# Will this change to a Trainium2 kernel pass its check?

The kernel runs 3 model parts in a row (bertb, ebf, cerebras) on the 8 cores of one Trainium2 chip. It is written with Tile and Bass and kept as a source tree under src/, which a build step joins into one file. The check builds it, runs it in the instruction-level simulator with the race detector on, and compares the outputs with a reference. The source before the change passes.

## The change

~~~diff
--- a/src/common/stream.py
+++ b/src/common/stream.py
@@ -8,6 +8,7 @@
     halves: list
     done: int
     third: tuple = ()
+    offset: int = 0
 def by_chunks(source, k):
     rows = slice(None)
     return [((rows, slice(0, k)), source[:, 0:k]), ((rows, slice(k, None)), source[:, k:])]
@@ -19,11 +20,15 @@
     after: int
     third: tuple
 def place(arena, units):
-    out = {}
+    out, ring = {}, []
     for u, unit in enumerate(units):
         assert len(unit.halves) == 2, unit.name
-        t = arena.place(unit.name, unit.shape, BF16, BASE + u % N_SLOT * SLOT)
-        out[unit.name] = Placed(unit.name, t, u, unit.halves, units[u - N_SLOT].done if u >= N_SLOT else 0, unit.third)
+        after = 0
+        if not unit.offset:
+            after = ring[-N_SLOT].done if len(ring) >= N_SLOT else 0
+            ring.append(unit)
+        offset = unit.offset or BASE + (len(ring) - 1) % N_SLOT * SLOT
+        out[unit.name] = Placed(unit.name, arena.place(unit.name, unit.shape, BF16, offset), u, unit.halves, after, unit.third)
     return out
 def load(nc, s, units):
     for p in units:
--- a/src/ebf/attend.py
+++ b/src/ebf/attend.py
@@ -68,7 +68,7 @@
     tables.load(k, tables.LOG_EXP)
     k.nc.scalar.wait_ge(k.s.pool, n.pool)
     exponential(k, n, 0)
-def emit(k, n):
+def emit(k, n, diagonals):
     nc, s, att, t = k.nc, k.s, k.s.att, k.t
     for h in range(HEADS):
         if h + 1 < HEADS:
@@ -78,11 +78,11 @@
         if h == 0:
             nc.tensor.wait_ge(s.dve, n.dve - 9)
         elif h == 1:
-            conv.taps(k, n.pe, n.dve, 0, 7)
+            conv.taps(k, n.pe, n.dve, diagonals[0], 0, 7)
         elif h == 3:
-            conv.taps(k, n.pe + 2, n.dve + 1, 1, 7)
+            conv.taps(k, n.pe + 2, n.dve + 1, diagonals[1], 1, 7)
         elif h == 5:
-            conv.taps(k, n.pe + 3, n.dve + 2, 2, 7)
+            conv.taps(k, n.pe + 3, n.dve + 2, diagonals[2], 2, 7)
         elif h == 7:
             conv.project(k, n.pe + 4, n.dve + 3, 0, 7)
         turn(k, n, h)
--- a/src/ebf/conv.py
+++ b/src/ebf/conv.py
@@ -3,9 +3,10 @@
 from src.common.types import ALU
 from src.common.vec import column
 from src.ebf.config import MID, NEAR, TAPS
-def taps(k, pe, dve, g, bank):
+def taps(k, pe, dve, pool, g, bank):
     nc, s, t = k.nc, k.s, k.t
     nc.tensor.wait_ge(s.dve, dve)
+    nc.tensor.wait_ge(s.pool, pool)
     for c in range(4 * g, 4 * g + 4):
         u = t["uT"][:, c, :].rearrange("p (g q) -> p g q", g=3)
         op = accumulate(nc, k.arena.bank(bank, 128, MID, MID * (c % 4)), [(t["dg7"][:, c, j, :], u[:, :, j : j + NEAR]) for j in range(TAPS)])
--- a/src/ebf/plan.py
+++ b/src/ebf/plan.py
@@ -68,11 +68,11 @@
         window = lambda q: bass.AP(pbpad, pid * -32 + (736 - 256 * (2 - q) + 6 * b * PB), [[1, 40], [PB, 6], [1, D]])
         parts = [(slice(40 * q, 40 * q + 40), window(q)) for q in range(3)]
         return Unit(f"ebf_bias{b}", [LOC, 6, D], parts[0:2], PE_ATTEND + 2 + 4 * b, parts[2])
-    part = lambda b, done: Unit(f"ebf_in{b}", [128, 6, D], by_chunks(w("in", D * b, D * b + D), 3), PE_GATE + done)
+    part = lambda b, done, offset=0: Unit(f"ebf_in{b}", [128, 6, D], by_chunks(w("in", D * b, D * b + D), 3), PE_GATE + done, (), offset)
     out = [
-        Unit("ebf_k", [128, 6, D], by_chunks(w("k", 0, D), 3), PE_KEYS + 7),
-        Unit("ebf_v", [128, 6, D], by_chunks(w("v", 0, D), 3), PE_GATE),
-        part(2, 6), part(3, 12), bias(0), part(0, 19), part(1, 26),
+        Unit("ebf_k", [128, 6, D], by_chunks(w("k", 0, D), 3), PE_KEYS + 7, (), A.DIAG),
+        Unit("ebf_v", [128, 6, D], by_chunks(w("v", 0, D), 3), PE_GATE, (), A.DIAG + A.SLOT),
+        part(2, 6, A.DIAG + 2 * A.SLOT), part(3, 12), bias(0), part(0, 19), part(1, 26),
         Unit("ebf_q", [128, 6, D], by_chunks(w("q", 0, D), 3), PE_SCALE),
         bias(1),
     ]
--- a/src/ebf/taps.py
+++ b/src/ebf/taps.py
@@ -1,17 +1,22 @@
 from src.common.types import ALU
 from src.common.vec import column
 from src.ebf.config import LOC, OWN, own
-def gate(k, n):
+from src.ebf.plan import PE_GATE
+def gate(k, n, lo, hi):
+    k.nc.gpsimd.wait_ge(k.s.pe, PE_GATE + 6)
+    k.nc.gpsimd.wait_ge(k.s.pool, n.pool)
+    diagonals(k, "dg7", column("ebf_taps"), 7, lo, hi)
+    return n._replace(pool=n.pool + hi - lo)
+def merge(k, n):
+    mid = k.t["vec"][:, column("ebf_merge_taps") + 12 : column("ebf_merge_taps") + 24]
+    k.nc.gpsimd.tensor_scalar(mid, mid, 1.0, None, ALU.add).then_inc(k.s.pool, 1)
+    k.nc.gpsimd.wait_ge(k.s.pool, n.pool + 1)
+    diagonals(k, "dg3", column("ebf_merge_taps"), 3, 0, 12)
+    return n._replace(pool=n.pool + 13)
+def query_bias(k, n):
     b_q = k.t["vec"][:, column("ebf_b_q") : column("ebf_b_q") + 6]
     k.nc.vector.tensor_scalar(b_q, b_q, 0.125, None, ALU.mult).then_inc(k.s.dve, 1)
-    diagonals(k, "dg7", column("ebf_taps"), 7)
-    return n._replace(dve=n.dve + 13)
-def merge(k, n):
-    mid = k.t["vec"][:, column("ebf_merge_taps") + 12 : column("ebf_merge_taps") + 24]
-    k.nc.vector.tensor_scalar(mid, mid, 1.0, None, ALU.add).then_inc(k.s.dve, 1)
-    k.nc.vector.wait_ge(k.s.dve, n.dve + 1)
-    diagonals(k, "dg3", column("ebf_merge_taps"), 3)
-    return n._replace(dve=n.dve + 13)
+    return n._replace(dve=n.dve + 1)
 def select(k, n):
     k.nc.gpsimd.memset(k.t["ones_f"][:], 1.0).then_inc(k.s.pool, 1)
     for name, first in (("sel", OWN), ("ha_own", OWN), ("qT", LOC)):
@@ -29,10 +34,10 @@
     for name in ("mT", "hid1T"):
         k.nc.gpsimd.memset(k.t[name][:, :, OWN:], 0.0).then_inc(k.s.pool, 1)
     return n._replace(pool=n.pool + 2)
-def diagonals(k, out, first, taps):
+def diagonals(k, out, first, taps, lo, hi):
     t, shape = k.t, [128, taps, 128]
-    for c in range(12):
+    for c in range(lo, hi):
         tap = t["vec"][:, first + c : first + c + 12 * (taps - 1) + 1 : 12]
         eye = t["ident"][:].unsqueeze(1).broadcast_to(shape)
-        k.nc.vector.tensor_tensor(t[out][:, c], eye, tap.unsqueeze(2).broadcast_to(shape), ALU.mult).then_inc(k.s.dve, 1)
+        k.nc.gpsimd.tensor_tensor(t[out][:, c], eye, tap.unsqueeze(2).broadcast_to(shape), ALU.mult).then_inc(k.s.pool, 1)
 
--- a/src/schedule.py
+++ b/src/schedule.py
@@ -78,8 +78,7 @@
     n = norms.norm_a(k, n)
     exchange.grant(k, "kv_free", pe=projected)
     normed = n.dve
-    n = taps.gate(k, n)
-    n = taps.merge(k, n)
+    n = taps.query_bias(k, n)
     before_up = n
     ffn.up(k, n, normed)
     n = ffn.down(k, before_up)
@@ -91,8 +90,9 @@
     ebf_project.send(k, n)
     n = taps.prob_rows(k, n)
     n = norms.norm_m0(k, n, bertb_plan.PE_END)
-    output.send(k, n)
     exchange.grant(k, "hand_free", dve=n.dve)
+    n = taps.gate(k, n, 0, 4)
+    first = n.pool
     n = gate.up(k, n)
     n = ebf_project.queries(k, n)
     queries = n
@@ -100,7 +100,11 @@
     ebf_attend.begin(k, queries._replace(pe=n.pe))
     n = gate.gains(k, n)
     n = taps.late_pads(k, n)
-    n = ebf_attend.emit(k, n)
+    rest = n.pool
+    n = taps.gate(k, n, 4, 12)
+    n = taps.merge(k, n)
+    n = ebf_attend.emit(k, n, (first, rest + 4, rest + 8))
+    output.send(k, n)
     n = cer_load.zero(k, n)
     cer_load.rows(k, n, pid)
     stream.load(k.nc, k.s, [u for u in k.u.values() if u.after > ebf_plan.PE_ATTEND])
~~~

## Review

The change moves the diagonal products to gpsimd and places three weight units at A.DIAG. What does src/schedule.py show as the order of phases before the changed calls?

~~~text
$ cat -n src/schedule.py | sed -n '1,80p'
1	from contextlib import ExitStack
2	from src.bertb import attend_order, ffn, load, mix, norms, output, project
3	from src.bertb import plan as bertb_plan
4	from src.cerebras import attend as cer_attend
5	from src.cerebras import fold
6	from src.cerebras import load as cer_load
7	from src.cerebras import mlp as cer_mlp
8	from src.cerebras import out as cer_out
9	from src.cerebras import output as cer_output
10	from src.cerebras import plan as cer_plan
11	from src.cerebras import project as cer_project
12	from src.common import arena as A
13	from src.common import consts, exchange, sems, stream, vec
14	from src.common.kernel import Kernel
15	from src.common.types import BF16, Counts
16	from src.ebf import attend as ebf_attend
17	from src.ebf import gate, hand, merge, mlp, norm_in, taps
18	from src.ebf import load as ebf_load
19	from src.ebf import output as ebf_output
20	from src.ebf import plan as ebf_plan
21	from src.ebf import project as ebf_project
22	def run(tc, ins, outs):
23	    nc = tc.nc
24	    with ExitStack() as stack:
25	        arena = A.Arena(nc, stack)
26	        t = consts.tensors(arena) | bertb_plan.tensors(arena) | ebf_plan.tensors(arena)
27	        early, late = t | cer_plan.early(arena), cer_plan.tensors(arena)
28	        t = early | late
29	        shapes = {"y0": [1280, 768], "y1": [768, 768], "y1_all": [256, 768], "xpad": [264, 768], "pbpad": [12, ebf_plan.PB]}
30	        dram = {name: nc.dram_tensor(f"{name}_rows", shape, BF16) for name, shape in shapes.items()}
31	        k = Kernel(nc, sems.alloc(tc), t, {}, arena, ins, dram)
32	        d0, d1 = k.s.done
33	        first = [x[:] for x in early.values()] + [arena.psum[:]] + [dram[x][:] for x in ("y1", "y1_all", "xpad", "pbpad")]
34	        with tc.tile_critical(name="bertb_ebf", done={(d0, 1): [dram["y0"][:]], (d0, 2): first}):
35	            first_loads(k)
36	            pid = nc.sync.partition_id()
37	            k.u.update(stream.place(arena, bertb_plan.units(ins) + ebf_plan.units(ins, dram["pbpad"], pid) + cer_plan.units(ins, pid)))
38	            first += [u.tensor[:] for u in k.u.values()]
39	            n = bertb(k, pid)
40	            n = ebf(k, n, pid)
41	        store(nc, tc, pid, [(outs[0][:, :], dram["y0"][:, :])])
42	        last = [x[:] for name, x in late.items() if name != "y2_all0"] + [t[name][:] for name in cer_plan.FROM_BEFORE]
43	        last += [u.tensor[:] for u in k.u.values() if u.name.startswith("cerebras")] + [arena.psum[:], dram["y1_all"][:]]
44	        with tc.tile_critical(name="cerebras", done={(d1, 1): [dram["y1"][:]], (d1, 2): [t["y2_all0"][:]], (d1, 3): last}):
45	            cerebras(k, n, pid)
46	        pairs = [(outs[2][128 * i : 128 * i + 128, :], t[f"y2_all{i}"][:]) for i in range(2)]
47	        store(nc, tc, pid, [(outs[1][:, :], dram["y1"][:, :])] + pairs)
48	def first_loads(k):
49	    consts.load_id(k.nc, k.s, k.t)
50	    load.first(k)
51	def bertb(k, pid):
52	    nc, s, t = k.nc, k.s, k.t
53	    n = consts.emit(nc, s, Counts(), k.arena, t)
54	    early = [u for u in k.u.values() if not u.after]
55	    stream.load(nc, s, early[:6])
56	    load.rows_sync(k)
57	    load.own_sync(k, pid)
58	    stream.load(nc, s, early[6:])
59	    vec.load(nc, s, k.ins, t["vec_rows"])
60	    cer_load.columns(k, pid)
61	    ebf_load.position_bias(k)
62	    n = project.frames(k, n)
63	    n = project.emit(k, n)
64	    n = project.half_of_b(k, n)
65	    n = attend_order.emit(k, n)
66	    n = ffn.pads(k, n)
67	    n = mix.send_segs(k, n)
68	    n = mix.send_rest(k, n)
69	    padded = n.pool
70	    n = ffn.zero_rows(k, n)
71	    load.late_sync(k)
72	    ebf_load.rows(k, n.pool)
73	    ffn.residual(k)
74	    n = vec.transpose(nc, s, n, k.arena, t["vec_rows"], t["ident"], t["vec"], 4)
75	    n = ffn.project(k, n, padded)
76	    stream.load(nc, s, [u for u in k.u.values() if 0 < u.after <= ebf_plan.PE_ATTEND])
77	    projected = n.pe
78	    n = norms.norm_a(k, n)
79	    exchange.grant(k, "kv_free", pe=projected)
80	    normed = n.dve
~~~

Line 54 of src/schedule.py takes units with after equal to 0 as early, so the three units moved to A.DIAG likely load with the first group. What do the remaining lines of src/schedule.py show?

~~~text
$ cat -n src/schedule.py | sed -n '80,150p'
80	    normed = n.dve
81	    n = taps.gate(k, n)
82	    n = taps.merge(k, n)
83	    before_up = n
84	    ffn.up(k, n, normed)
85	    n = ffn.down(k, before_up)
86	    n = norms.norm_m1(k, n, bertb_plan.PE_DOWN + 1)
87	    return taps.select(k, n)
88	def ebf(k, n, pid):
89	    n = norm_in.emit(k, n)
90	    n = ebf_project.keys_values(k, n)
91	    ebf_project.send(k, n)
92	    n = taps.prob_rows(k, n)
93	    n = norms.norm_m0(k, n, bertb_plan.PE_END)
94	    output.send(k, n)
95	    exchange.grant(k, "hand_free", dve=n.dve)
96	    n = gate.up(k, n)
97	    n = ebf_project.queries(k, n)
98	    queries = n
99	    n = gate.scale(k, n)
100	    ebf_attend.begin(k, queries._replace(pe=n.pe))
101	    n = gate.gains(k, n)
102	    n = taps.late_pads(k, n)
103	    n = ebf_attend.emit(k, n)
104	    n = cer_load.zero(k, n)
105	    cer_load.rows(k, n, pid)
106	    stream.load(k.nc, k.s, [u for u in k.u.values() if u.after > ebf_plan.PE_ATTEND])
107	    n = merge.project(k, n)
108	    n = merge.emit(k, n)
109	    n = fold.bias_column(k, n)
110	    column = n.dve
111	    n = mlp.norm_m(k, n)
112	    normed = n.dve
113	    n = fold.keys_queries(k, n, column, 3)
114	    n = mlp.turn(k, n, normed)
115	    before_up = n
116	    mlp.up(k, n, n.dve)
117	    n = fold.weights(k, n, "kq", ebf_plan.PE_NORM_M + 1)
118	    n = mlp.down(k, before_up._replace(dve=n.dve))
119	    n = hand.norm_rows(k, n)
120	    normed = n.dve
121	    n = fold.values(k, n, 1)
122	    n = hand.send(k, n, normed)
123	    n = fold.weights(k, n, "v", ebf_plan.PE_HAND + 1)
124	    exchange.grant(k, "cer_free", dve=n.dve)
125	    ebf_output.send(k, n)
126	    exchange.collect(k, "out0", output.SENDS, k.s.done[0], k.dram["y0"])
127	    exchange.close(k, n, k.s.done[0])
128	    return n
129	def cerebras(k, n, pid):
130	    n = cer_load.masks(k, n)
131	    cer_load.residual(k, pid)
132	    n = cer_project.emit(k, n)
133	    n = cer_attend.emit(k, n)
134	    n = cer_out.emit(k, n)
135	    n = cer_mlp.emit(k, n)
136	    exchange.collect(k, "out1", ebf_output.SENDS, k.s.done[1], k.dram["y1"])
137	    for i in range(2):
138	        n = cer_mlp.total(k, n, i)
139	        cer_output.send(k, n, i)
140	        exchange.collect(k, "out2" + "ab"[i], 1, k.s.done[1], k.t[f"y2_all{i}"])
141	    exchange.leave(k, 15, output.SENDS + ebf_output.SENDS + 2)
142	def store(nc, tc, pid, pairs):
143	    with tc.If(pid == 0):
144	        for out, src in pairs:
145	            nc.sync.dma_start(out=out, in_=src)
~~~

How does src/common/stream.py wait before a load and count its completion, and how do readers wait for a unit?

~~~text
$ cat -n src/common/stream.py | sed -n '1,70p'
1	from typing import NamedTuple
2	from src.common.arena import BASE, N_SLOT, SLOT
3	from src.common.sems import N_LOAD
4	from src.common.types import BF16
5	class Unit(NamedTuple):
6	    name: str
7	    shape: list
8	    halves: list
9	    done: int
10	    third: tuple = ()
11	def by_chunks(source, k):
12	    rows = slice(None)
13	    return [((rows, slice(0, k)), source[:, 0:k]), ((rows, slice(k, None)), source[:, k:])]
14	class Placed(NamedTuple):
15	    name: str
16	    tensor: object
17	    number: int
18	    halves: list
19	    after: int
20	    third: tuple
21	def place(arena, units):
22	    out = {}
23	    for u, unit in enumerate(units):
24	        assert len(unit.halves) == 2, unit.name
25	        t = arena.place(unit.name, unit.shape, BF16, BASE + u % N_SLOT * SLOT)
26	        out[unit.name] = Placed(unit.name, t, u, unit.halves, units[u - N_SLOT].done if u >= N_SLOT else 0, unit.third)
27	    return out
28	def load(nc, s, units):
29	    for p in units:
30	        if p.after:
31	            nc.sync.wait_ge(s.pe, p.after)
32	        if p.number >= N_LOAD:
33	            nc.sync.wait_ge(s.load[p.number % N_LOAD], 32 * (p.number // N_LOAD))
34	        for index, source in p.halves:
35	            nc.sync.dma_start(out=p.tensor[index], in_=source).then_inc(s.load[p.number % N_LOAD], 16)
36	        if p.third:
37	            nc.sync.dma_start(out=p.tensor[p.third[0]], in_=p.third[1]).then_inc(s.first[p.name], 16)
38	def arrived(engine, s, p):
39	    engine.wait_ge(s.load[p.number % N_LOAD], 32 * (p.number // N_LOAD + 1))
40	    if p.third:
41	        engine.wait_ge(s.first[p.name], 16)
~~~

Where does src/common/arena.py put DIAG and SLOT, and what lies next to that range?

~~~text
$ cat -n src/common/arena.py | sed -n '1,80p'
1	from src.common.types import BF16, F32, U8
2	BASE = 16512
3	SLOT = 9216
4	N_SLOT = 11
5	CONST = BASE + N_SLOT * SLOT
6	CONST_BYTES = 4096
7	DIAG = CONST + CONST_BYTES
8	DIAG_BYTES = 30720
9	WORK = DIAG + DIAG_BYTES
10	END = 229344
11	BANK = 512
12	class Arena:
13	    def __init__(self, nc, stack):
14	        self.nc = nc
15	        stack.enter_context(nc.sbuf_tensor("slab", [128, END - BASE], U8))
16	        self.psum = nc.alloc_psum_tensor("psum", [128, 8 * BANK], F32)
17	        self.psum16 = self.psum[:].bitcast(BF16)
18	    def place(self, name, shape, dtype, offset):
19	        assert BASE <= offset and offset % 32 == 0, (name, offset)
20	        return self.nc.alloc_sbuf_tensor_at(name, shape, dtype, offset=offset)
21	    def bank(self, b, rows, cols, lo=0, row0=0):
22	        return self.psum[row0 : row0 + rows, b * BANK + lo : b * BANK + lo + cols]
23	    def bank16(self, b, rows, cols, lo=0):
24	        return self.psum16[0:rows, 2 * b * BANK + lo : 2 * b * BANK + lo + cols]
25	def table(arena, base, limit, rows):
26	    out = {}
27	    for name, shape, dtype, offset in rows:
28	        size = 4 if dtype == F32 else 2
29	        for n in shape[1:]:
30	            size *= n
31	        assert base + offset + size <= limit, (name, base + offset + size, limit)
32	        out[name] = arena.place(name, shape, dtype, base + offset)
33	    return out
~~~

Which tensors does src/ebf/plan.py place, at which offsets, and what are the PE counts of its units?

~~~text
$ cat -n src/ebf/plan.py | sed -n '1,80p'
1	from concourse import bass
2	from src.bertb import plan as before
3	from src.common import arena as A
4	from src.common.stream import Unit, by_chunks
5	from src.common.types import BF16, F32
6	from src.ebf.config import D, LOC, MID, OWN
7	PE_NORM = before.PE_END
8	PE_KEYS = PE_NORM + 2
9	PE_GATE = PE_KEYS + 8
10	PE_QUERIES = PE_GATE + 26
11	PE_SCALE = PE_QUERIES + 6
12	PE_ATTEND = PE_SCALE + 1
13	PE_PROJECT = PE_ATTEND + 6
14	PE_MERGE = PE_PROJECT + 9
15	PE_NORM_M = PE_MERGE + 4
16	PE_UP = PE_NORM_M + 3
17	PE_DOWN = PE_UP + 12
18	PE_HAND = PE_DOWN + 1
19	PE_END = PE_HAND + 2
20	B_V, B_MERGE, B_DOWN = 0, 768, 1536
21	PB = 1552
22	def tensors(arena):
23	    diagonals = A.table(arena, A.DIAG, A.WORK, [("dg7", [128, 12, 7, 128], BF16, 0), ("dg3", [128, 12, 3, 128], BF16, 21504)])
24	    return diagonals | A.table(
25	        arena, A.WORK, A.END,
26	        [
27	            ("rows1", [128, 2304], BF16, 0),
28	            ("mixn", [128, D], BF16, 4608),
29	            ("mixT1", [128, 6, LOC], BF16, 6144),
30	            ("aT", [128, 12, LOC], BF16, 9632),
31	            ("uT", [128, 12, LOC], BF16, 12512),
32	            ("cT", [128, 12, LOC], BF16, 15392),
33	            ("sq", [128, 12, LOC], BF16, 18272),
34	            ("mean_g", [128, LOC], F32, 21152),
35	            ("var_g", [LOC, 2], F32, 21632),
36	            ("diag_g", [LOC, LOC], F32, 27840),
37	            ("gated", [128, 12, MID], BF16, 22112),
38	            ("pairT", [128, 12, MID], BF16, 24576),
39	            ("mT", [128, 12, 128], BF16, 15392),
40	            ("ones_f", [128, 128], F32, 74592),
41	            ("prob", [128, 2, D], BF16, 29344),
42	            ("probT", [128, 2, 6, 128], BF16, 32416),
43	            ("key_all", [128, 8, 6, OWN], BF16, 35648),
44	            ("value_all", [128, 6, D], BF16, 44864),
45	            ("xhat", [LOC, D], BF16, 54080),
46	            ("haT", [128, 6, LOC], BF16, 55616),
47	            ("hgT", [128, 6, LOC], BF16, 57056),
48	            ("key_own", [128, 6, OWN], BF16, 58496),
49	            ("value_own", [OWN, D], BF16, 59648),
50	            ("qT", [128, 6, 128], BF16, 61184),
51	            ("x2", [OWN, D], BF16, 65792),
52	            ("xhat2", [OWN, D], BF16, 67328),
53	            ("h2T", [128, 6, OWN], BF16, 68864),
54	            ("hid1T", [128, 12, 128], BF16, 18464),
55	            ("y1", [OWN, D], BF16, 61184),
56	            ("hand_all", [128, 8, 6, 32], BF16, 62720),
57	            ("max_sum", [LOC, 24], F32, 28320),
58	            ("sel", [LOC, 128], BF16, 74336),
59	            ("ha_own", [128, 6, 128], BF16, 68672),
60	            ("xhat3", [32, D], BF16, 54080),
61	            ("hand_own", [128, 6, 32], BF16, 58496),
62	        ],
63	    )
64	def units(ins, pbpad, pid):
65	    w = lambda name, c0, c1: ins[f"ebf_w_{name}"][:, c0:c1].rearrange("(k p) n -> p k n", p=128)
66	    rows = lambda name, r0, r1: ins[f"ebf_w_{name}"][r0:r1, :].rearrange("(k p) n -> p k n", p=128)
67	    def bias(b):
68	        window = lambda q: bass.AP(pbpad, pid * -32 + (736 - 256 * (2 - q) + 6 * b * PB), [[1, 40], [PB, 6], [1, D]])
69	        parts = [(slice(40 * q, 40 * q + 40), window(q)) for q in range(3)]
70	        return Unit(f"ebf_bias{b}", [LOC, 6, D], parts[0:2], PE_ATTEND + 2 + 4 * b, parts[2])
71	    part = lambda b, done: Unit(f"ebf_in{b}", [128, 6, D], by_chunks(w("in", D * b, D * b + D), 3), PE_GATE + done)
72	    out = [
73	        Unit("ebf_k", [128, 6, D], by_chunks(w("k", 0, D), 3), PE_KEYS + 7),
74	        Unit("ebf_v", [128, 6, D], by_chunks(w("v", 0, D), 3), PE_GATE),
75	        part(2, 6), part(3, 12), bias(0), part(0, 19), part(1, 26),
76	        Unit("ebf_q", [128, 6, D], by_chunks(w("q", 0, D), 3), PE_SCALE),
77	        bias(1),
78	    ]
79	    for b in range(2):
80	        out.append(Unit(f"ebf_out{b}", [128, 6, D], by_chunks(rows("out", D * b, D * b + D), 3), PE_PROJECT + 3))
~~~

DIAG holds dg7 at byte 0 and dg3 at byte 21504, with three SLOT units reaching byte 27648, and load waits on s.load by unit number. Hazards are the shared DIAG bytes, the s.load waits by number, and PE and pool counts. What does src/bertb/plan.py place, and how many units does it list?

~~~text
$ cat -n src/bertb/plan.py | sed -n '1,80p'
1	from concourse import bass
2	from src.bertb.config import D, HALF, LOC, T, WIDE
3	from src.common import arena as A
4	from src.common.stream import Unit, by_chunks
5	from src.common.types import BF16, F32
6	PAD = T + 8
7	def tensors(arena):
8	    first = [
9	        ("xs", [128, 10, D], BF16, 0),
10	        ("xT", [128, 6, PAD], BF16, 15360),
11	        ("wkqv", [128, 3, 6, 192], BF16, 30816),
12	        ("ka", [128, T], BF16, 42336),
13	        ("kb", [128, T], BF16, 44896),
14	        ("qa", [128, T], BF16, 47456),
15	        ("qbn", [64, PAD], BF16, 50016),
16	        ("qb", [128, 8 * HALF], BF16, 52608),
17	        ("vab", [128, 10, 2, 128], BF16, 54080),
18	        ("recv", [128, 8, WIDE], BF16, 59200),
19	        ("rows0", [128, 2112], BF16, 62272),
20	        ("own", [120, 2, D], BF16, 67136),
21	        ("gm_bm", [120, 2, D], BF16, 70208),
22	        ("pm", [128, 12], F32, 73280),
23	        ("nm", [128, 16], BF16, 73344),
24	        ("y0a", [128, 384], BF16, 73568),
25	        ("y0b", [120, D], BF16, 75104),
26	    ]
27	    over_xs = [
28	        ("pt", [128, 4, 512], BF16, 0),
29	        ("mixa", [64, PAD], BF16, 4096),
30	        ("send", [128, 8, LOC], BF16, 6688),
31	        ("rinv", [64, 512], F32, 9632),
32	        ("kept", [64, 2, 480], F32, 11680),
33	    ]
34	    ffn = [
35	        ("zhat0", [128, 384], BF16, 15392),
36	        ("zhat1", [120, D], BF16, 16896),
37	        ("x1T", [128, 6, WIDE], BF16, 18432),
38	        ("hidT", [128, 24, WIDE], BF16, 20736),
39	        ("tmp0", [128, 384], F32, 15392),
40	        ("gm_bm0", [128, 2, 384], BF16, 33024),
41	        ("tmp1", [120, D], F32, 29952),
42	    ]
43	    return A.table(arena, A.WORK, A.END, first + over_xs + ffn)
44	PE_PROJECT, PE_ATTEND, PE_VEC, PE_OUT, PE_NORM, PE_UP, PE_DOWN, PE_END = 1, 17, 20, 23, 25, 29, 53, 58
45	ATT = {"sc": 48, "mx": 48, "nm": 16, "rw": 16, "rc": 5, "st": 50, "ex": 50, "av": 50, "mv": 5}
46	B_KQV, B_O, B_DOWN = 0, 576, 1344
47	def units(ins):
48	    wo, up, down = ins["bertb_w_o"], ins["bertb_w_up"], ins["bertb_w_down"]
49	    lo, hi = slice(0, 64), slice(64, 128)
50	    out = []
51	    for h in range(2):
52	        a = bass.AP(wo, 128 * h * D, [[D, 64], [192 * D, 4], [1, D]])
53	        b = bass.AP(wo, 64 * D, [[D, 64], [192 * D, 4], [1, D]])
54	        out.append(Unit(f"bertb_wo{h}", [128, 4, D], [(lo, a), (hi, b)], PE_NORM))
55	    for b in range(4):
56	        src = up[:, 768 * b : 768 * b + 768].rearrange("(k p) n -> p k n", p=128)
57	        out.append(Unit(f"bertb_up{b}", [128, 6, 768], by_chunks(src, 3), PE_UP + 6 * b + 6))
58	    for b in range(4):
59	        src = down[768 * b : 768 * b + 768, :].rearrange("(k p) n -> p k n", p=128)
60	        out.append(Unit(f"bertb_down{b}", [128, 6, D], by_chunks(src, 3), PE_DOWN + b + 2))
61	    return out
~~~

bertb lists ten units. Where does src/ebf/conv.py read dg7, and what waits stand before those reads?

~~~text
$ cat -n src/ebf/conv.py | sed -n '1,70p'
1	from src.common import stream
2	from src.common.mm import accumulate, cols
3	from src.common.types import ALU
4	from src.common.vec import column
5	from src.ebf.config import MID, NEAR, TAPS
6	def taps(k, pe, dve, g, bank):
7	    nc, s, t = k.nc, k.s, k.t
8	    nc.tensor.wait_ge(s.dve, dve)
9	    for c in range(4 * g, 4 * g + 4):
10	        u = t["uT"][:, c, :].rearrange("p (g q) -> p g q", g=3)
11	        op = accumulate(nc, k.arena.bank(bank, 128, MID, MID * (c % 4)), [(t["dg7"][:, c, j, :], u[:, :, j : j + NEAR]) for j in range(TAPS)])
12	    op.then_inc(s.pe, 1)
13	    nc.vector.wait_ge(s.pe, pe + 1)
14	    chunks = slice(4 * g, 4 * g + 4)
15	    a = t["aT"][:, chunks, :].rearrange("p c (g q) -> p c g q", g=3)[:, :, :, 3:37]
16	    conv = k.arena.bank(bank, 128, 4 * MID).rearrange("p (c g q) -> p c g q", c=4, g=3)
17	    nc.vector.tensor_tensor(t["gated"][:, chunks, :].rearrange("p c (g q) -> p c g q", g=3), a, conv, ALU.mult).then_inc(s.dve, 1)
18	def project(k, pe, gated, g, bank):
19	    nc, s, t = k.nc, k.s, k.t
20	    bias = cols(t["vec"], column("ebf_b_out"), 6)
21	    nc.tensor.wait_ge(s.dve, gated)
22	    for b in range(2):
23	        stream.arrived(nc.tensor, s, k.u[f"ebf_out{b}"])
24	    for m in range(3 * g, 3 * g + 3):
25	        w = lambda c: k.u[f"ebf_out{c // 6}"].tensor[:, c % 6, 128 * m : 128 * m + 128]
26	        op = accumulate(nc, k.arena.bank(bank, 128, MID, MID * (m % 3)), [(w(c), t["gated"][:, c, :]) for c in range(12)])
27	    op.then_inc(s.pe, 1)
28	    nc.vector.wait_ge(s.pe, pe + 1)
29	    for m in range(3 * g, 3 * g + 3):
30	        nc.vector.tensor_scalar(t["pairT"][:, 6 + m, :], k.arena.bank(bank, 128, MID, MID * (m % 3)), bias[m], None, ALU.add).then_inc(s.dve, 1)
~~~

In src/ebf/gate.py, which PE increments close ebf_in2, and does any step before PE_GATE plus 6 need gpsimd?

~~~text
$ cat -n src/ebf/gate.py | sed -n '1,80p'
1	from src.common import hidden, stream
2	from src.common.mm import accumulate, cols
3	from src.common.types import ACT, ALU
4	from src.common.vec import column
5	from src.ebf.config import CH, EPS, LOC
6	ORDER = tuple(range(12, 24)) + tuple(range(12))
7	SUM_AT, VAR_AT = 13, 20
8	def up(k, n):
9	    nc, s, t = k.nc, k.s, k.t
10	    bias = cols(t["vec"], column("ebf_b_in"), 24)
11	    for i, h in enumerate(ORDER):
12	        if i == SUM_AT:
13	            sum_channels(k, n)
14	            center(k, n)
15	        if i == VAR_AT:
16	            variance(k, n)
17	        w = k.u[f"ebf_in{h // 6}"]
18	        if h % 6 == 0:
19	            stream.arrived(nc.tensor, s, w)
20	        if i < 4:
21	            nc.tensor.wait_ge(s.dve, n.dve - 6)
22	            nc.tensor.wait_ge(s.act, n.act)
23	        ps, free = k.arena.bank(i % 4, 128, LOC), (s.act, n.act + i - 3) if i >= 4 else None
24	        weights = lambda c: w.tensor[:, c, 128 * (h % 6) : 128 * (h % 6) + 128]
25	        dst = t["uT"][:, h - 12, :] if h >= 12 else t["aT"][:, h, :]
26	        pairs, pe = [(weights(c), t["hgT"][:, c, :]) for c in range(6)], n.pe + i + 1 + (i >= SUM_AT) + (i >= VAR_AT)
27	        hidden.chunk(k, ps, pairs, free, pe, dst, ACT.Gelu_apprx_tanh, bias[h])
28	    return n._replace(pe=n.pe + 26, act=n.act + 24, dve=n.dve + 5, pool=n.pool + 1)
29	def sum_channels(k, n):
30	    k.nc.tensor.wait_ge(k.s.act, n.act + 12)
31	    k.nc.tensor.wait_ge(k.s.dve, n.dve)
32	    ones = k.t["ones"][:, 0:128]
33	    accumulate(k.nc, k.arena.bank(4, 128, LOC), [(ones, k.t["uT"][:, c, :]) for c in range(12)]).then_inc(k.s.pe, 1)
34	def everywhere(stat):
35	    return stat.unsqueeze(1).broadcast_to([128, 12, LOC])
36	def center(k, n):
37	    nc, s, t = k.nc, k.s, k.t
38	    nc.vector.wait_ge(s.pe, n.pe + SUM_AT + 1)
39	    nc.vector.tensor_scalar(t["mean_g"][:], k.arena.bank(4, 128, LOC), 1.0 / CH, None, ALU.mult).then_inc(s.dve, 1)
40	    nc.vector.wait_ge(s.dve, n.dve + 1)
41	    nc.vector.tensor_tensor(t["cT"][:], t["uT"][:], everywhere(t["mean_g"][:]), ALU.subtract).then_inc(s.dve, 1)
42	    nc.vector.wait_ge(s.dve, n.dve + 2)
43	    nc.vector.tensor_tensor(t["sq"][:], t["cT"][:], t["cT"][:], ALU.mult).then_inc(s.dve, 1)
44	def variance(k, n):
45	    nc, s, t = k.nc, k.s, k.t
46	    nc.tensor.wait_ge(s.dve, n.dve + 3)
47	    var = k.arena.bank(5, LOC, 1)
48	    accumulate(nc, var, [(t["sq"][:, c, :], t["ones"][:, 0:1]) for c in range(12)]).then_inc(s.pe, 1)
49	    nc.vector.wait_ge(s.pe, n.pe + VAR_AT + 2)
50	    nc.vector.tensor_scalar(t["var_g"][:, 0:1], var, 1.0 / CH, EPS, ALU.mult, ALU.add).then_inc(s.dve, 1)
51	    nc.gpsimd.wait_ge(s.dve, n.dve + 4)
52	    nc.gpsimd.tensor_tensor(t["var_g"][:, 1:2], t["var_g"][:, 0:1], t["par"][0:LOC, 4:5], ALU.pow).then_inc(s.pool, 1)
53	    nc.vector.wait_ge(s.pool, n.pool + 1)
54	    nc.vector.tensor_scalar(t["diag_g"][:], t["ident"][0:LOC, 0:LOC], t["var_g"][:, 1:2], None, ALU.mult).then_inc(s.dve, 1)
55	def scale(k, n):
56	    nc, s, t = k.nc, k.s, k.t
57	    nc.tensor.wait_ge(s.dve, n.dve)
58	    rstd = k.arena.bank(4, 128, LOC)
59	    accumulate(nc, rstd, [(t["ones_f"][0:LOC, :], t["diag_g"][:])]).then_inc(s.pe, 1)
60	    nc.vector.wait_ge(s.pe, n.pe + 1)
61	    nc.vector.tensor_tensor(t["cT"][:], t["cT"][:], everywhere(rstd), ALU.mult).then_inc(s.dve, 1)
62	    return n._replace(pe=n.pe + 1, dve=n.dve + 1)
63	def gains(k, n):
64	    nc, s, t = k.nc, k.s, k.t
65	    gain, bias = cols(t["vec"], column("ebf_g_s"), 12), cols(t["vec"], column("ebf_b_s"), 12)
66	    nc.vector.wait_ge(s.dve, n.dve)
67	    nc.scalar.wait_ge(s.dve, n.dve)
68	    for c in range(7):
69	        nc.vector.tensor_scalar(t["uT"][:, c, :], t["cT"][:, c, :], gain[c], bias[c], ALU.mult, ALU.add).then_inc(s.dve, 1)
70	    for c in range(7, 12):
71	        nc.scalar.activation(out=t["uT"][:, c, :], in_=t["cT"][:, c, :], func=ACT.Identity, bias=bias[c], scale=gain[c]).then_inc(s.act, 1)
72	    nc.vector.wait_ge(s.dve, n.dve + 7)
73	    nc.vector.wait_ge(s.act, n.act + 5)
74	    for side, edge in ((2, slice(0, 4)), (3, slice(LOC - 4, LOC))):
75	        nc.vector.tensor_scalar(t["uT"][:, :, edge], t["uT"][:, :, edge], t["par"][:, side : side + 1], None, ALU.mult).then_inc(s.dve, 1)
76	    return n._replace(dve=n.dve + 9, act=n.act + 5)
~~~

Unit ebf_in2 is read before PE_GATE plus 6. In src/ebf/merge.py, which waits stand before the dg3 products, and does a dve wait there reach past the removed increments?

~~~text
$ cat -n src/ebf/merge.py | sed -n '1,80p'
1	from src.common import stream, tables
2	from src.common.mm import accumulate, cols, pair
3	from src.common.types import ACT, ALU
4	from src.common.vec import column
5	from src.ebf import conv
6	from src.ebf.config import LOC, MID, OWN, near
7	from src.ebf.plan import B_MERGE
8	def project(k, n):
9	    nc, s, t = k.nc, k.s, k.t
10	    w = k.u["ebf_o"]
11	    bias = cols(t["vec"], column("ebf_b_o"), 6)
12	    nc.tensor.wait_ge(s.dve, n.dve)
13	    for c in range(6):
14	        op = nc.tensor.transpose(k.arena.bank16(c // 3, 128, LOC, LOC * (c % 3)), t["mixn"][0:LOC, 128 * c : 128 * c + 128], t["ident"][0:LOC, 0:LOC])
15	        if c % 3 == 2:
16	            op.then_inc(s.pe, 1)
17	    flat = lambda b: t["mixT1"][:, 3 * b : 3 * b + 3, :].rearrange("p c q -> p (c q)")
18	    nc.vector.wait_ge(s.pe, n.pe + 1)
19	    nc.vector.tensor_copy(flat(0), k.arena.bank16(0, 128, 3 * LOC)).then_inc(s.dve, 1)
20	    nc.scalar.wait_ge(s.pe, n.pe + 2)
21	    nc.scalar.copy(flat(1), k.arena.bank16(1, 128, 3 * LOC)).then_inc(s.act, 1)
22	    conv.project(k, n.pe + 2, n.dve, 1, 5)
23	    stream.arrived(nc.tensor, s, w)
24	    nc.tensor.wait_ge(s.dve, n.dve + 1)
25	    nc.tensor.wait_ge(s.act, n.act + 1)
26	    for m in range(6):
27	        free = (s.act if m % 2 == 0 else s.dve, n.act + 1 + (m - 2) // 2 if m % 2 == 0 else n.dve + 4 + (m - 1) // 2) if m >= 3 else None
28	        ps = k.arena.bank(2 + m % 3, 128, MID)
29	        weights = lambda c: w.tensor[:, c, 128 * m : 128 * m + 128]
30	        accumulate(nc, ps, [(weights(c), near(t["mixT1"][:, c, :])) for c in range(6)], after=free).then_inc(s.pe, 1)
31	        dst, pe = t["pairT"][:, m, :], n.pe + 3 + m + 1
32	        if m % 2:
33	            nc.scalar.wait_ge(s.pe, pe)
34	            nc.scalar.activation(out=dst, in_=ps, func=ACT.Identity, bias=bias[m]).then_inc(s.act, 1)
35	        else:
36	            nc.vector.wait_ge(s.pe, pe)
37	            nc.vector.tensor_scalar(dst, ps, bias[m], None, ALU.add).then_inc(s.dve, 1)
38	    nc.vector.wait_ge(s.dve, n.dve + 7)
39	    nc.vector.wait_ge(s.act, n.act + 4)
40	    for side, edge in ((2, slice(0, 1)), (3, slice(MID - 1, MID))):
41	        nc.vector.tensor_scalar(t["pairT"][:, :, edge], t["pairT"][:, :, edge], t["par"][:, side : side + 1], None, ALU.mult).then_inc(s.dve, 1)
42	    return n._replace(pe=n.pe + 9, dve=n.dve + 9, act=n.act + 4)
43	def emit(k, n):
44	    nc, s, t = k.nc, k.s, k.t
45	    nc.tensor.wait_ge(s.dve, n.dve)
46	    nc.tensor.wait_ge(s.act, n.act)
47	    for b in range(2):
48	        ps = pair(k.arena, 4, 128)[:, b]
49	        part = slice(384 * b, 384 * b + 384)
50	        accumulate(nc, ps, [(t["sel"][:], t["y0b"][:, part])], stop=False)
51	        accumulate(nc, ps, [(t["ones"][:, 0:128], t["rows1"][:, B_MERGE + 384 * b : B_MERGE + 384 * b + 384])], start=False, stop=False)
52	    for g in range(3):
53	        for c in range(4 * g, 4 * g + 4):
54	            x = t["pairT"][:, c, :].rearrange("p (g q) -> p g q", g=3)
55	            op = accumulate(nc, k.arena.bank(g, 128, OWN, OWN * (c % 4)), [(t["dg3"][:, c, j, :], x[:, :, j : j + 32]) for j in range(3)])
56	        op.then_inc(s.pe, 1)
57	        out = t["mT"][:, 4 * g : 4 * g + 4, 0:OWN]
58	        if g % 2:
59	            nc.scalar.wait_ge(s.pe, n.pe + g + 1)
60	            nc.scalar.copy(out, k.arena.bank(g, 128, 4 * OWN).rearrange("p (c q) -> p c q", c=4)).then_inc(s.act, 1)
61	        else:
62	            nc.vector.wait_ge(s.pe, n.pe + g + 1)
63	            nc.vector.tensor_copy(out, k.arena.bank(g, 128, 4 * OWN).rearrange("p (c q) -> p c q", c=4)).then_inc(s.dve, 1)
64	    nc.tensor.wait_ge(s.pool, n.pool)
65	    tables.load(k, tables.SILU)
66	    for i in range(2):
67	        stream.arrived(nc.tensor, s, k.u[f"ebf_merge{i}"])
68	    for c in range(12):
69	        if c % 4 == 0:
70	            nc.tensor.wait_ge(s.act if c == 4 else s.dve, n.act + 1 if c == 4 else n.dve + 1 + c // 8)
71	        w = k.u[f"ebf_merge{c // 6}"].tensor[:, c % 6]
72	        for b in range(2):
73	            op = accumulate(nc, pair(k.arena, 4, 128)[:, b], [(t["mT"][:, c, :], w[:, 384 * b : 384 * b + 384])], start=False, stop=c == 11)
74	    op.then_inc(s.pe, 1)
75	    return n._replace(pe=n.pe + 4, dve=n.dve + 2, act=n.act + 1)
~~~

src/ebf/merge.py reads dg3 at line 55 on PE while the pool wait stands at line 64, after it; a DMA chain through rows and a later unit could still order it. In src/cerebras/load.py, which engine and counts do zero and rows use after emit?

~~~text
$ cat -n src/cerebras/load.py | sed -n '1,70p'
1	from concourse import bass
2	from src.cerebras.config import COLS, MASKED, T
3	from src.cerebras.plan import B_DOWN, B_O, B_V
4	from src.common.types import ALU
5	from src.common.vec import column
6	def columns(k, pid):
7	    for name in ("cerebras_b_q", "cerebras_b_k"):
8	        c = column(name)
9	        for i, first in enumerate((pid % 2 * 256, 128)):
10	            row = k.t["vec_rows"][c % 128 + i : c % 128 + i + 1, c // 128, :]
11	            k.nc.sync.dma_start(out=row, in_=k.ins[name][bass.ds(first, 128)].unsqueeze(0)).then_inc(k.s.first["vec2"], 16)
12	def zero(k, n):
13	    k.nc.gpsimd.wait_ge(k.s.dve, n.dve)
14	    k.nc.gpsimd.memset(k.t["rows2"][:], 0.0).then_inc(k.s.pool, 1)
15	    return n._replace(pool=n.pool + 1)
16	def rows(k, n, pid):
17	    nc, t, ins = k.nc, k.t["rows2"], k.ins
18	    nc.sync.wait_ge(k.s.pool, n.pool)
19	    for i, first in enumerate((pid % 2 * 256, 128)):
20	        nc.sync.dma_start(out=t[0:1, B_V + 128 * i : B_V + 128 * i + 128], in_=ins["cerebras_b_v"][bass.ds(first, 128)].unsqueeze(0)).then_inc(k.s.first["row2"], 16)
21	    for col, name in ((B_O, "cerebras_b_o"), (B_DOWN, "cerebras_b_down")):
22	        nc.sync.dma_start(out=t[0:1, col : col + COLS], in_=ins[name][:].unsqueeze(0)).then_inc(k.s.first["row2"], 16)
23	def masks(k, n):
24	    nc, s, mask, par = k.nc, k.s, k.t["mask"], k.t["par"]
25	    nc.gpsimd.memset(mask[:, 0:2, :], 0.0).then_inc(s.pool, 1)
26	    nc.gpsimd.wait_ge(s.pool, n.pool + 1)
27	    for i in range(2):
28	        nc.gpsimd.affine_select(
29	            out=mask[:, i, :], in_=mask[:, i, :], compare_op=ALU.is_ge, fill=MASKED, base=128 * i, pattern=[[-1, T]], channel_multiplier=1
30	        ).then_inc(s.pool, 1)
31	    nc.vector.wait_ge(s.pool, n.pool + 3)
32	    nc.vector.tensor_scalar(mask[:, 2, :], mask[:, 0, :], par[:, 1:2], None, ALU.mult).then_inc(s.dve, 1)
33	    nc.vector.wait_ge(s.dve, n.dve + 1)
34	    nc.vector.scalar_tensor_tensor(mask[:, 2, :], mask[:, 1, :], par[:, 0:1], mask[:, 2, :], ALU.mult, ALU.add).then_inc(s.dve, 1)
35	    return n._replace(pool=n.pool + 3, dve=n.dve + 2)
36	def residual(k, pid):
37	    k.nc.sync.wait_ge(k.s.rx["seg2"], 16)
38	    rows = k.dram["y1_all"][:, bass.ds(pid % 4 * COLS, COLS)].rearrange("(i p) n -> p i n", p=128)
39	    k.nc.sync.dma_start(out=k.t["xs2"][:], in_=rows).then_inc(k.s.first["xs2"], 16)
~~~

Which numbers and after counts do ebf_o and ebf_out have in src/ebf/plan.py?

~~~text
$ cat -n src/ebf/plan.py | sed -n '76,105p'
76	        Unit("ebf_q", [128, 6, D], by_chunks(w("q", 0, D), 3), PE_SCALE),
77	        bias(1),
78	    ]
79	    for b in range(2):
80	        out.append(Unit(f"ebf_out{b}", [128, 6, D], by_chunks(rows("out", D * b, D * b + D), 3), PE_PROJECT + 3))
81	    out.append(Unit("ebf_o", [128, 6, D], by_chunks(w("o", 0, D), 3), PE_MERGE))
82	    for b in range(2):
83	        out.append(Unit(f"ebf_merge{b}", [128, 6, D], by_chunks(rows("merge", D * b, D * b + D), 3), PE_NORM_M))
84	    for b in range(2):
85	        out.append(Unit(f"ebf_up{b}", [128, 6, D], by_chunks(w("mup", D * b, D * b + D), 3), PE_UP + 6 * b + 6))
86	    for b in range(2):
87	        out.append(Unit(f"ebf_down{b}", [128, 6, D], by_chunks(rows("mdown", D * b, D * b + D), 3), PE_HAND))
88	    return out
~~~

ebf_o is number 21 and ebf_merge0 and ebf_merge1 are 22 and 23, with after counts at bertb_down1 to bertb_down3, so they load before rows waits for pool. What waits does accumulate in src/common/mm.py add before its products, given that dg3 is read through it?

~~~text
$ cat -n src/common/mm.py | sed -n '1,40p'
1	def accumulate(nc, out, pairs, start=True, stop=True, after=None):
2	    for i, (lhsT, rhs) in enumerate(pairs):
3	        op = nc.tensor.matmul(out, lhsT, rhs, start=start and i == 0, stop=stop and i == len(pairs) - 1)
4	        if after and i == 0:
5	            op.wait_op(after[0], after[1], "sem-ge")
6	    return op
7	def warm(k, bank, n):
8	    for _ in range(n):
9	        k.nc.tensor.matmul(k.arena.bank(bank, 128, 512), k.t["ident"][:], k.t["ones"][:], start=True, stop=True)
10	def pair(arena, bank, m):
11	    return arena.bank(bank, m, 1024).rearrange("p (b x) -> p b x", b=2)[:, :, 0:384]
12	def halves(ap):
13	    return ap.rearrange("p (b x) -> p b x", b=2)
14	def cols(vec, first, n):
15	    return [vec[:, first + i : first + i + 1] for i in range(n)]
~~~

accumulate adds no pool wait. Does the check report an unordered access to dg3?

## Verdict

1. The change moves dg7 and dg3 products from vector to gpsimd, puts ebf_k, ebf_v and ebf_in2 at DIAG, and sends y0 after attend.emit.
2. DIAG bytes: the units end at 27648. gate waits for PE_GATE + 6, after ebf_in2's last chunk (gate.py 11-27; hidden.chunk unread). Closed as far as read.
3. Loads: numbers 10 to 13 wait on load semaphores of earlier units, already issued (stream.py 32-33). Closed.
4. Queue: gate's gpsimd wait needs early gate chunks; variance comes later. No cycle found.
5. dg7: conv.taps gets pool waits first, rest + 4, rest + 8. Closed.
6. dg3 weighs most. Before, vector wrote it, and PE's dve waits (merge.py 45) covered that. Now taps.merge on gpsimd raises pool from rest + 8 to rest + 9 for the middle taps, and its twelve writes of dg3 raise it to rest + 21. PE reads dg3 at merge.py 55; the pool wait stands at line 64. conv.taps stops at rest + 8. ebf_out and ebf_o load before sync's pool wait in cer_load.rows, so no DMA chain orders them. The write and read are unordered: a data race, even if gpsimd likely finishes first.

Forecast: data race.

## The check

~~~text
tile_stack_bertb_ebf_cerebras.py: 48 modules, 2176 lines
E   concourse.bass_interp.WorkerRaceCondition: Worker process crashed during simulation: 1 (exit code 1), 2 (exit code 1), 3 (exit code 1), 4 (exit code 1), 5 (exit code 1), 6 (exit code 1), 7 (exit code 1), 8 (exit code 1)
E   Worker 1 raised bass_rust.RaceCondition: Single-core race (core 0)
E   READ(timed_kernel/dg3_134) without proper synchronization with prior op WRITE(timed_kernel/dg3_134) which is Pool instruction #63, but this READ is only synchronized with Pool instructions through #61.
E   Prior Instruction I-2273 :  PL TensorTensor wait:S[pool]>=57 out=[dt.bfloat16@timed_kernel/dg3_134_set:[[4608, 128], [1, 384]]] in=[dt.bfloat16@timed_kernel/ident_94_set:[[128, 128], [0, 3], [1, 128]], dt.float32@timed_kernel/vec_97_set+256:[[384, 128], [12, 3], [0, 128]]] op=AluOpType.mult  update:S[pool]++1 layer=timed_kernel
E   Current Instruction I-3685 :  PE Matmult out=[dt.float32@psum_set:[[4096, 128], [1, 96]]] in=[dt.bfloat16@timed_kernel/pairT_146_set:[[1224, 128], [34, 3], [1, 32]], dt.bfloat16@timed_kernel/dg3_134_set:[[4608, 128], [1, 128]]] start_tensor_calc=True stop_tensor_calc=False tile_size=(128, 128) tile_position=(0, 0)  layer=timed_kernel
E   Prior WRITE AP: PhysicalAccessPattern(ap=[[4608, 128], [1, 384]], offset=0, dtype=dt.bfloat16, dynamic_ap_info=None, memref='timed_kernel/dg3_134', memsetref='timed_kernel/dg3_134_set', shape_register=None, bass_ap=None)
E   Current READ AP: PhysicalAccessPattern(ap=[[4608, 128], [1, 128]], offset=0, dtype=dt.bfloat16, dynamic_ap_info=None, memref='timed_kernel/dg3_134', memsetref='timed_kernel/dg3_134_set', shape_register=None, bass_ap=None)
E   Shadow view of prior WRITE:1719
E   Shadow view of current READ:1216
E   Prior Instruction Traceback:
E     File "test_sim_stack_bertb_ebf_cerebras.py", line 1161, in test_tile_stack_bertb_ebf_cerebras
E       _rtest()
E     File "test_sim_stack_bertb_ebf_cerebras.py", line 867, in test_tile_stack_bertb_ebf_cerebras
E       _ret = tile_stack_bertb_ebf_cerebras_kernel(tc, ins, outs)
E     File "src/main.py:15, in tile_stack_bertb_ebf_cerebras_kernel
E       schedule__run(tc, ins, outs)
E     File "src/schedule.py:40, in schedule__run
E       n = schedule__ebf(k, n, pid)
E     File "src/schedule.py:105, in schedule__ebf
E       n = ebf_taps__merge(k, n)
E     File "src/ebf/taps.py:14, in ebf_taps__merge
E       ebf_taps__diagonals(k, "dg3", common_vec__column("ebf_merge_taps"), 3, 0, 12)
E     File "src/ebf/taps.py:42, in ebf_taps__diagonals
E       k.nc.gpsimd.tensor_tensor(t[out][:, c], eye, tap.unsqueeze(2).broadcast_to(shape), common_types__ALU.mult).then_inc(k.s.pool, 1)
E   Current Instruction Traceback:
E     File "test_sim_stack_bertb_ebf_cerebras.py", line 1161, in test_tile_stack_bertb_ebf_cerebras
E       _rtest()
E     File "test_sim_stack_bertb_ebf_cerebras.py", line 867, in test_tile_stack_bertb_ebf_cerebras
E       _ret = tile_stack_bertb_ebf_cerebras_kernel(tc, ins, outs)
E     File "src/main.py:15, in tile_stack_bertb_ebf_cerebras_kernel
E       schedule__run(tc, ins, outs)
E     File "src/schedule.py:40, in schedule__run
E       n = schedule__ebf(k, n, pid)
E     File "src/schedule.py:112, in schedule__ebf
E       n = ebf_merge__emit(k, n)
E     File "src/ebf/merge.py:55, in ebf_merge__emit
E       op = common_mm__accumulate(nc, k.arena.bank(g, 128, ebf_config__OWN, ebf_config__OWN * (c % 4)), [(t["dg3"][:, c, j, :], x[:, :, j : j + 32]) for j in range(3)])
E     File "src/common/mm.py:3, in common_mm__accumulate
E       op = nc.tensor.matmul(out, lhsT, rhs, start=start and i == 0, stop=stop and i == len(pairs) - 1)
E   caused by RuntimeError: in instruction I-3685: OpDebugInfo(OpDebugInfoData { op_name: None, tensorizer_id: None, filename: Some("tile_stack_bertb_ebf_cerebras.py"), lineno: Some(47), bass_funcname: Some("common_mm__accumulate"), kernel_name: Some("test_tile_stack_bertb_ebf_cerebras:timed_kernel"), 
E   (The other workers' errors are in this exception's `raised`, and on stderr.)
1 failed
~~~

## Finding the cause

The check did report it: the PE read of dg3 at line 55 of src/ebf/merge.py is ordered with Pool only through instruction 61, while the write named is Pool instruction 63. Does moving the pool wait of line 64 ahead of the loop at line 52 make the check pass?

The message names a single-core race on dg3: the PE Matmult of src/ebf/merge.py line 55 reads chunk 0, which a gpsimd TensorTensor of taps.merge writes, and PE is synchronized with Pool through instruction 61, while the write is 63. The change moved the dg3 products from vector to gpsimd, so the dve waits of PE, such as line 45, no longer cover them. The last pool wait on PE before line 55 is that of conv.taps for group 2, rest + 8, which covers dg7; merge then adds 13 increments, one for the middle taps and twelve for dg3. The wait for n.pool, which includes these, stands at line 64, after the products.

~~~diff
--- a/src/ebf/merge.py
+++ b/src/ebf/merge.py
@@ -49,6 +49,7 @@
         part = slice(384 * b, 384 * b + 384)
         accumulate(nc, ps, [(t["sel"][:], t["y0b"][:, part])], stop=False)
         accumulate(nc, ps, [(t["ones"][:, 0:128], t["rows1"][:, B_MERGE + 384 * b : B_MERGE + 384 * b + 384])], start=False, stop=False)
+    nc.tensor.wait_ge(s.pool, n.pool)
     for g in range(3):
         for c in range(4 * g, 4 * g + 4):
             x = t["pairT"][:, c, :].rearrange("p (g q) -> p g q", g=3)
@@ -61,7 +62,6 @@
         else:
             nc.vector.wait_ge(s.pe, n.pe + g + 1)
             nc.vector.tensor_copy(out, k.arena.bank(g, 128, 4 * OWN).rearrange("p (c q) -> p c q", c=4)).then_inc(s.dve, 1)
-    nc.tensor.wait_ge(s.pool, n.pool)
     tables.load(k, tables.SILU)
     for i in range(2):
         stream.arrived(nc.tensor, s, k.u[f"ebf_merge{i}"])
~~~

The check likely passes: PE then waits for every gpsimd increment up to the memset of rows2 before it reads dg3, and that memset waits on vector work of attend.emit, which does not depend on the merge products, so no cycle arises.

~~~text
tile_stack_bertb_ebf_cerebras.py: 48 modules, 2176 lines
Relative error of output 0 in the simulator: 3.541e-03
Relative error of output 1 in the simulator: 5.658e-03
Relative error of output 2 in the simulator: 6.468e-03
1 passed
~~~

The fix was run again with one part left out at a time (lines of the changed kernel):
- src/ebf/merge.py:52: needed; without it: E   concourse.bass_interp.WorkerRaceCondition: Worker process crashed during simulation: 1 (exit code 1), 2 (exit code 1), 3 (exit code 1), 4 (exit code 1), 5 (exit code 1), 6 (exit code 1), 7 (exit c
- src/ebf/merge.py:64: not needed, the check passes without it.

What is left of the fix, which passes:

~~~diff
--- a/src/ebf/merge.py
+++ b/src/ebf/merge.py
@@ -49,6 +49,7 @@
         part = slice(384 * b, 384 * b + 384)
         accumulate(nc, ps, [(t["sel"][:], t["y0b"][:, part])], stop=False)
         accumulate(nc, ps, [(t["ones"][:, 0:128], t["rows1"][:, B_MERGE + 384 * b : B_MERGE + 384 * b + 384])], start=False, stop=False)
+    nc.tensor.wait_ge(s.pool, n.pool)
     for g in range(3):
         for c in range(4 * g, 4 * g + 4):
             x = t["pairT"][:, c, :].rearrange("p (g q) -> p g q", g=3)
~~~

## Why

The change moves the products that fill dg3 from vector to gpsimd in src/ebf/taps.py, so they increment s.pool instead of s.dve. In src/ebf/merge.py the tensor engine's dve wait at line 45 therefore no longer covers them. The pool wait given to conv.taps for group 2 stops at rest + 8, which covers dg7, and the wait for n.pool stood at line 64, after line 55 reads dg3. The run reported a RaceCondition on dg3: a PE read synchronized through Pool instruction 61, against a write by instruction 63. With a pool wait before the loop the check passed; without it a WorkerRaceCondition came back.

In these runs the dg3 read held where a wait on the writing engine's semaphore, counting the writes, stood before it, and failed where none did.

Read before the verdict: src/schedule.py:1-80, src/schedule.py:80-150, src/common/stream.py:1-70, src/common/arena.py:1-80, src/ebf/plan.py:1-80, src/bertb/plan.py:1-80, src/ebf/conv.py:1-70, src/ebf/gate.py:1-80, src/ebf/merge.py:1-80, src/cerebras/load.py:1-70, src/ebf/plan.py:76-105, src/common/mm.py:1-40.
